# Will this change to a Trainium2 kernel pass its check?

The kernel runs 3 model parts in a row (internvit, dcn, santa) on the 8 cores of one Trainium2 chip. It is written with Tile and Bass and kept as a source tree under src/, which a build step joins into one file. The check builds it, runs it in the instruction-level simulator with the race detector on, and compares the outputs with a reference. The source before the change passes.

## The change

~~~diff
--- a/src/common/flow.py
+++ b/src/common/flow.py
@@ -18,8 +18,8 @@
         self.done, self.lanes, self.section, self.loads = done, lanes, section, {}
         for name, lane in lanes.items():
             setattr(self, name, lane)
-    def load(self, lane, sem, out, in_):
-        lane.eng.dma_start(out=out, in_=in_).then_inc(sem, 16)
+    def load(self, lane, sem, out, in_, **how):
+        lane.eng.dma_start(out=out, in_=in_, **how).then_inc(sem, 16)
         self.loads[sem] = self.loads.get(sem, 0) + 16
         return (sem, self.loads[sem], self.section)
     def finish(self, mark, *tensors):
--- a/src/common/stream.py
+++ b/src/common/stream.py
@@ -16,19 +16,23 @@
             if i == part:
                 return self.slot(key)[:, at : at + a * b].rearrange("p (a b) -> p a b", a=a)
             at += a * b
-    def issue(self, flow, upto, credit=None):
+    def issue(self, flow, upto, credit=None, fine=False):
         flow.sp.wait(credit)
         last = self.keys.index(upto)
         while self.next <= last:
             key = self.keys[self.next]
-            for part, (src, _) in enumerate(self.loads[key]):
-                self.marks[key] = flow.load(flow.sp, self.sems[self.slots[key]], self.view(key, part), src)
+            for part, (src, (a, b)) in enumerate(self.loads[key]):
+                out, sem = self.view(key, part), self.sems[self.slots[key]]
+                if not fine:
+                    self.marks[key] = flow.load(flow.sp, sem, out, src)
+                for i in range(a if fine else 0):
+                    self.marks[key] = flow.load(flow.sp, sem, out[:, i, :], src[:, i, :], max_dma_last_dim=512)
             flow.finish(self.marks[key], self.slot(key))
             self.next += 1
-    def behind_sends(self, flow, upto):
+    def behind_sends(self, flow, upto, **how):
         m = flow.pool.tick(flow.pool.eng.memset(self.beat[:], 0.0))
         flow.finish(m, self.beat)
-        self.issue(flow, upto, m)
+        self.issue(flow, upto, m, **how)
     def ready(self, lane, key):
         lane.wait(self.marks[key])
 
--- a/src/internvit/attend.py
+++ b/src/internvit/attend.py
@@ -22,8 +22,6 @@
         f.dve.wait(m)
         self.free[u] = f.dve.tick(nc.vector.tensor_reduce(v.mneg[:, s % 2, qb, 64:65], buf[:], AX.XY, ALU.max, negate=True))
         self.units += 1
-    def projected(self, f):
-        return (f.pe.sem, f.pe.n, f.pe.section)
     def max_row(self, f, s):
         half, h = STAGES[s]
         v, nc = self.v, self.k.nc
--- a/src/internvit/enter.py
+++ b/src/internvit/enter.py
@@ -6,19 +6,18 @@
 def run(k, v, att):
     pp = k.arena.pp
     with k.flows.section("vit_attention") as f:
-        k.stream.issue(f, "c0")
-        k.spid = k.nc.sync.partition_id()
+        k.stream.issue(f, "down3")
         turn, proj = Turn(k, f, v), Project(k, f, v)
         vbank = [pp[2][:, i, :].rearrange("p (b c) -> p b c", b=4) for i in range(2)]
+        rows_of_bias(k, f, v)
         turn.block(2)
         turn.block(3)
-        rows_of_bias(k, f, v)
         proj.lift()
         xa = [turn.out[i] for i in range(2, 4)]
         k0, q, k1 = pp[1][:, 0, :], pp[1][:, 1, :], pp[3][:, 0, :]
-        proj.heads(1, 0, k0, xa)
         turn.block(4)
         turn.block(5)
+        proj.heads(1, 0, k0, xa)
         proj.heads(0, 0, q, xa)
         turn.block(6)
         turn.block(7)
@@ -33,21 +32,21 @@
         f.pe.wait(proj.spreadable)
         proj.values(0, vbank[0], xa, 0)
         att.max_unit(f, 0, 0, [proj.done[1, 0, 0], proj.done[0, 0, 0], proj.done[1, 1, 0], proj.columns])
+        att.max_unit(f, 0, 1, [turned, proj.copied[1, 1]])
         proj.values(0, vbank[0], xa, 1)
-        att.max_unit(f, 0, 1, [turned, proj.copied[1, 1]])
+        att.max_unit(f, 0, 2)
         proj.values(1, vbank[1], xb, 0)
-        att.max_unit(f, 0, 2)
+        att.max_unit(f, 0, 3)
         proj.values(1, vbank[1], xb, 1)
-        att.max_unit(f, 0, 3)
-        f.pe.wait(proj.done[0, 0, 0], proj.copied[0, 0])
-        proj.heads(0, 1, q, xb)
-        proj.close(0, 1, q)
         att.max_row(f, 0)
         f.pe.wait(proj.done["v", 1], proj.done["v", 0])
-        projected = att.projected(f)
-        att.mixfree = [proj.copied[1, 0], proj.copied[0, 1]]
-        att.ready = {1: [proj.done[1, 0, 1], proj.done[0, 0, 1], proj.done[1, 1, 1]], 2: [proj.done[0, 1, 0]], 3: [proj.done[0, 1, 1]]}
-        att.stage(f, 0, True)
+        att.mixfree = [proj.copied[1, 0], None]
+        att.ready[1] = [proj.done[1, 0, 1], proj.done[0, 0, 1], proj.done[1, 1, 1]]
+        f.pe.wait(proj.done[0, 0, 0], proj.copied[0, 0])
+        half = lambda i: lambda: proj.heads(0, 1, q, xb, range(4 * i, 4 * i + 4))
+        att.stage(f, 0, True, between={5: [half(0)], 6: [half(1), lambda: proj.close(0, 1, q)]})
+        att.mixfree[1] = proj.copied[0, 1]
+        att.ready.update({2: [proj.done[0, 1, 0]], 3: [proj.done[0, 1, 1]]})
         att.stage(f, 1, True, v.mixa)
         att.stage(f, 2, True, v.mixa)
         last = att.read[att.blocks - 1]
@@ -55,8 +54,8 @@
         f.finish(att.exps[att.blocks - 1], pp[2])
         f.finish(att.row[3], v.qa, pp[0], pp[3])
         f.finish(last, pp[1], v.qa, v.ka, v.va, v.pT, k.c.ident)
-        f.finish(projected, v.xnT)
-        f.finish(att.read[0], v.srall, v.lift, k.c.invs, k.c.inv)
+        f.finish(proj.closed[0, 1], v.xnT)
+        f.finish(att.read[8], v.srall, v.lift, k.c.invs, k.c.inv)
         f.finish(proj.done[0, 1, 1], v.rsb, v.raw)
         f.finish(proj.done["v", 1], v.rscol)
         f.finish(proj.const, v.head, v.tail, k.c.rest, k.c.turn)
--- a/src/internvit/half_b.py
+++ b/src/internvit/half_b.py
@@ -16,7 +16,7 @@
 def run(k, v, m, att):
     pp = k.arena.pp
     with k.flows.section("vit_half_b") as f:
-        k.stream.behind_sends(f, "su0")
+        k.stream.behind_sends(f, "c1")
         xt, xb = prepare(k, f, v, m, pp[3][:, 1, :].bitcast(BF16).rearrange("p (k q) -> p k q", k=8))
         a = Half(k, f, v, m, "A", pp[0][:, 1, 0:128], f.dve)
         banks = [pair[:, 0, 0:256].rearrange("p (k q) -> p k q", k=4) for pair in (pp[0], pp[3])]
--- a/src/internvit/ln1.py
+++ b/src/internvit/ln1.py
@@ -14,28 +14,30 @@
     k.nc.scalar.preload_act_table_set(LOG_EXP)
     k.apid = k.nc.scalar.partition_id()
     xl = f.load(f.act, k.sems.own[0], v.xl[:], x[bass.ds(k.apid * P, P), :])
+    issued = f.act.tick(k.nc.scalar.copy(v.mr[:, 2:3], k.c.turn[:]))
+    f.finish(issued, k.c.turn)
     for i, n in enumerate(("g_a", "b_a")):
         f.load(f.act, k.sems.early, v.gb[:, i, :], ins[cfg.N + n].rearrange("(p j) -> p j", p=P))
     for b, n in enumerate("qkv"):
         e = f.load(f.act, k.sems.early, v.brow[0:1, b, :], ins[cfg.N + "b_" + n].rearrange("(o c) -> o c", o=1))
-    issued = f.act.tick(k.nc.scalar.copy(v.mr[:, 2:3], k.c.turn[:]))
-    f.finish(issued, k.c.turn)
     quarter(0)
+    f.sp.wait(issued)
     weights = [f.load(f.sp, k.sems.w[b], v.wraw[:, b], ins[cfg.N + "w_" + n].rearrange("(p j) c -> p j c", p=P)) for b, n in enumerate("qkv")]
     for mark in weights:
         f.finish(mark, v.wraw)
-    f.sp.wait(issued)
     for i in range(1, 4):
         quarter(i)
     f.finish(k.late.load(f, f.sp, k.sems.late), v.pk1)
     return xl, e, weights, issued
 def own_rows(k, v):
-    pairs = k.ins[cfg.N + "x"][0:384, :].rearrange("(n t) c -> t n c", t=2)
     x = k.ins[cfg.N + "x"]
+    pairs = x[0:384, :].rearrange("(n t) c -> t n c", t=2)
+    with k.flows.section("vit_first_loads") as f:
+        k.stream.issue(f, "up0")
     with k.flows.section("vit_own") as f:
-        pid = k.nc.gpsimd.partition_id()
+        k.spid = k.nc.sync.partition_id()
         for at, n, rows in ((0, 24, pairs[1]), (24, 24, pairs[0]), (48, 16, x[384:512, :]), (64, 64, x[512:1024, :])):
-            own = f.load(f.pool, k.sems.own[1], v.xo[at : at + n, :], rows[bass.ds(pid * n, n), :])
+            own = f.load(f.sp, k.sems.own[1], v.xo[at : at + n, :], rows[bass.ds(k.spid * n, n), :])
         f.finish(own, v.xo)
 def padding(k, v):
     with k.flows.section("vit_padding") as f:
@@ -46,12 +48,13 @@
         xl, e, weights, issued = start_loads(k, f, v)
         zeroed = f.dve.tick(nc.vector.memset(v.bsel[:], 0.0))
         f.finish(f.dve.tick(nc.vector.memset(v.lift[:], 0.0)), v.lift)
+        fixed_parts(k, f, v)
         warm(k, pp[1][:, 0, :], 16)
         turn = Turn(k, f, v)
         f.pe.wait(v.loaded[0])
         turn.block(0)
         turn.block(1)
-        warm(k, pp[1][:, 0, :], 24)
+        warm(k, pp[1][:, 0, :], 40)
         f.dve.wait(statistics_of(k, f, v.st6, v.xl, 2, xl))
         m = aggregate(k, f, [v.mr[:, 0:2]], [v.st6[:]])
         f.act.wait(m)
@@ -77,16 +80,15 @@
         f.finish(m, v.sr, v.mr, v.t9, v.lnv, v.xl, v.st6, c.eps6, pp[2])
         f.finish(t, c.ident, c.ones, pp[1])
         scale_weights(f, bsel, *weights)
-        fixed_parts(k, f, v)
         for b, pair in ((0, pp[0]), (1, pp[3])):
             f.finish(turn.out[b], v.xnT, pair)
 def fixed_parts(k, f, v):
-    for part, value, tensors in ((v.va[:, 0, :, 64:128], 1.0, ()), (v.va[:, 1, :, 0:64], 1.0, (v.va,)), (v.mneg[:], 0.0, (v.mneg,))):
+    parts = ((v.va[:, 0, :, 64:128], 1.0, ()), (v.va[:, 1, :, 0:64], 1.0, (v.va,)), (v.mneg[:], 0.0, (v.mneg,)))
+    parts += ((v.ka[64:128, :, :], 1.0, (v.ka,)), (v.qa[64:128, :, :], 0.0, (v.qa,)))
+    for part, value, tensors in parts:
         m = f.pool.tick(k.nc.gpsimd.memset(part, value))
         f.pool.wait(m)
         f.finish(m, *tensors)
-    for t, value in ((v.ka, 1.0), (v.qa, 0.0)):
-        f.finish(f.dve.tick(k.nc.vector.memset(t[64:128, :, :], value)), t)
 class Turn:
     def __init__(self, k, f, v):
         self.k, self.f, self.v = k, f, v
--- a/src/internvit/mlp.py
+++ b/src/internvit/mlp.py
@@ -7,7 +7,7 @@
     nc, pp = k.nc, k.arena.pp
     k.pid = nc.vector.partition_id()
     with k.flows.section("vit_mlp_a") as f:
-        k.stream.behind_sends(f, "sd0")
+        k.stream.behind_sends(f, "su2")
         nc.scalar.preload_act_table_set(GELU)
         b = Half(k, f, v, m, "B", pp[3][:, 1, 0:128], f.dve)
         up = Up(k, f, m, "A")
--- a/src/internvit/qkv.py
+++ b/src/internvit/qkv.py
@@ -23,7 +23,7 @@
         f.finish(m, v.ws, v.wraw, v.gain)
 class Project:
     def __init__(self, k, f, v):
-        self.k, self.f, self.v, self.done, self.copied = k, f, v, {}, {}
+        self.k, self.f, self.v, self.done, self.copied, self.closed = k, f, v, {}, {}, {}
         rows = v.srall[:].rearrange("p r c -> p (r c)")
         self.halves = [rows[:, cfg.HALF * h : cfg.HALF * (h + 1)].rearrange("p (n t) -> p t n", t=2) for h in range(2)]
     def rows(self, half, b):
@@ -59,7 +59,7 @@
         f, v, nc = self.f, self.v, self.k.nc
         s = slice(half * cfg.HALF, (half + 1) * cfg.HALF)
         f.pe.wait(self.const)
-        m = f.pe.tick(nc.tensor.matmul(bank, v.lift[:, P * i : P * (i + 1)], self.halves[half], start=False, stop=True))
+        m = self.closed[i, half] = f.pe.tick(nc.tensor.matmul(bank, v.lift[:, P * i : P * (i + 1)], self.halves[half], start=False, stop=True))
         out, a = (v.qa, v.ka)[i], slice(64, P)
         f.dve.wait(m, self.spreadable)
         self.done[i, half, 0] = f.dve.tick(nc.vector.tensor_mul(out[0:64, 0, s], bank[0:64, :], v.rsb[0:64, half, :]))
--- a/src/santa/mlp.py
+++ b/src/santa/mlp.py
@@ -7,7 +7,7 @@
 def run_up(k, s, b, c):
     pp, nc = k.arena.pp, k.nc
     with k.flows.section("santa_up") as f:
-        k.stream.behind_sends(f, "sd3")
+        k.stream.behind_sends(f, "sd3", fine=True)
         for p in (b, c):
             p.within(f)
         norm = Norm(k, f, s, spread(k, f, s, pp[2], b.evacuate), pp[2])
--- a/src/schedule.py
+++ b/src/schedule.py
@@ -24,8 +24,8 @@
 def internvit(k, line, v, m, d, s, att):
     ln1.statistics(k, v, lambda f, *ready: qkv.scale_weights(k, f, v, *ready))
     line.gather((v.srall[0 : ln1.ROWS], v.sr[0 : ln1.ROWS], "R p c -> S p R c"))
+    ln1.own_rows(k, v)
     enter.run(k, v, att)
-    ln1.own_rows(k, v)
     enter.to_owners(line, v.mixa, v.gotA)
     line.settle()
     half_b.run(k, v, m, att)
~~~

## Review

The diff changes Stream.issue so that a fine load is split into one transfer per index of a, and moves the last key of several issues. Following that hunk: how are slots, semaphores and marks set in src/common/stream.py, and does one semaphore serve several keys?

~~~text
$ cat -n src/common/stream.py | sed -n '1,60p'
1	class Stream:
2	    def __init__(self, tc, arena):
3	        self.arena = arena
4	        self.sems = [tc.alloc_semaphore(f"slot_{i}") for i in range(len(arena.ring))]
5	        self.keys, self.loads, self.slots, self.marks = [], {}, {}, {}
6	        self.next = 0
7	    def plan(self, loads, slots):
8	        for (key, parts), slot in zip(loads, slots, strict=True):
9	            self.keys.append(key)
10	            self.loads[key], self.slots[key] = parts, slot
11	    def slot(self, key):
12	        return self.arena.ring[self.slots[key]]
13	    def view(self, key, part=0):
14	        at = 0
15	        for i, (_, (a, b)) in enumerate(self.loads[key]):
16	            if i == part:
17	                return self.slot(key)[:, at : at + a * b].rearrange("p (a b) -> p a b", a=a)
18	            at += a * b
19	    def issue(self, flow, upto, credit=None):
20	        flow.sp.wait(credit)
21	        last = self.keys.index(upto)
22	        while self.next <= last:
23	            key = self.keys[self.next]
24	            for part, (src, _) in enumerate(self.loads[key]):
25	                self.marks[key] = flow.load(flow.sp, self.sems[self.slots[key]], self.view(key, part), src)
26	            flow.finish(self.marks[key], self.slot(key))
27	            self.next += 1
28	    def behind_sends(self, flow, upto):
29	        m = flow.pool.tick(flow.pool.eng.memset(self.beat[:], 0.0))
30	        flow.finish(m, self.beat)
31	        self.issue(flow, upto, m)
32	    def ready(self, lane, key):
33	        lane.wait(self.marks[key])
~~~

Stream keeps one semaphore per ring slot, so keys sharing a slot share a semaphore, and each mark comes from flow.load. The diff also edits Flow.load in src/common/flow.py. How are the counts, the section of a mark, waits and finishes handled there?

~~~text
$ cat -n src/common/flow.py | sed -n '1,75p'
1	from contextlib import contextmanager
2	ENGINES = ("pe", "act", "dve", "pool", "sp")
3	SETS = 3
4	class Lane:
5	    def __init__(self, eng, sem, section):
6	        self.eng, self.sem, self.section, self.n, self.seen = eng, sem, section, 0, {}
7	    def tick(self, ins):
8	        ins.then_inc(self.sem, 1)
9	        self.n += 1
10	        return (self.sem, self.n, self.section)
11	    def wait(self, *marks):
12	        for mark in marks:
13	            if mark is not None and mark[2] == self.section and self.seen.get(id(mark[0]), 0) < mark[1]:
14	                self.seen[id(mark[0])] = mark[1]
15	                self.eng.wait_ge(mark[0], mark[1])
16	class Flow:
17	    def __init__(self, done, lanes, section):
18	        self.done, self.lanes, self.section, self.loads = done, lanes, section, {}
19	        for name, lane in lanes.items():
20	            setattr(self, name, lane)
21	    def load(self, lane, sem, out, in_):
22	        lane.eng.dma_start(out=out, in_=in_).then_inc(sem, 16)
23	        self.loads[sem] = self.loads.get(sem, 0) + 16
24	        return (sem, self.loads[sem], self.section)
25	    def finish(self, mark, *tensors):
26	        self.done.setdefault(mark[:2], []).extend(t[:] for t in tensors)
27	    def end(self, *tensors, lanes=ENGINES):
28	        for name in lanes:
29	            if self.lanes[name].n:
30	                self.finish((self.lanes[name].sem, self.lanes[name].n), *tensors)
31	class Flows:
32	    def __init__(self, tc):
33	        nc = tc.nc
34	        self.tc, self.count = tc, 0
35	        self.engines = dict(pe=nc.tensor, act=nc.scalar, dve=nc.vector, pool=nc.gpsimd, sp=nc.sync)
36	        shared = dict(pool=tc.alloc_semaphore("pool"), sp=None)
37	        self.sems = [shared | {e: tc.alloc_semaphore(f"{e}{i}") for e in ENGINES[:3]} for i in range(SETS)]
38	    @contextmanager
39	    def section(self, name):
40	        sems = self.sems[self.count % SETS]
41	        self.count += 1
42	        done = {}
43	        flow = Flow(done, {e: Lane(self.engines[e], sems[e], self.count) for e in ENGINES}, self.count)
44	        with self.tc.tile_critical(name=name, done=done):
45	            yield flow
46	            for lane in flow.lanes.values():
47	                if lane.n:
48	                    done.setdefault((lane.sem, lane.n), [])
49	            for sem, n in flow.loads.items():
50	                done.setdefault((sem, n), [])
~~~

Flow counts restart per section, a wait is skipped unless the mark's section is the current one, and Lane pool shares one semaphore over SETS. Whether slot semaphores are cleared was not shown. Following stream.plan, ring, issue and behind_sends: which keys hold which slots, and where is each issue and ready?

~~~text
$ grep -rnE '\.plan\(|ring\b|stream\.|\.issue\(|behind_sends\(|tile_critical|own_rows|SLOTS|\bslots\b|\"sd|\"su|\"down|\"c0|fine' src
src/main.py:14:    for n in ("c0", "c1", "d1", "d2", "d3"):
src/internvit/config.py:16:    out += [(f"down{j}", [(rows("w_down")[:, 4 * j : 4 * j + 4, :], (4, D))]) for j in range(4)]
src/internvit/norm2.py:16:        w = [k.stream.view("wo0"), k.stream.view("wo1")]
src/internvit/feed.py:11:        w = [k.stream.view(f"up{g // 2 * 2 + i}") for i in range(2)]
src/internvit/feed.py:26:        w = k.stream.view(f"down{j // 4}")
src/internvit/mlp.py:10:        k.stream.behind_sends(f, "sd0")
src/internvit/mlp.py:19:                f.finish(o, v.gotB, k.stream.slot("wo0"), k.stream.slot("wo1"))
src/internvit/mlp.py:32:        f.finish(up.done[3], m.hA, *(k.stream.slot(f"up{j}") for j in range(4)))
src/internvit/mlp.py:40:        f.finish(done, m.hid, *(k.stream.slot(f"down{j}") for j in range(4)))
src/internvit/mlp.py:48:        f.finish(down(k, f, m, pp[3], up.out, range(3)), pp[3], k.stream.slot("down0"))
src/internvit/mlp.py:49:        f.finish(up.done[3], m.hB, *(k.stream.slot(f"up{j}") for j in range(4)))
src/internvit/half_b.py:19:        k.stream.behind_sends(f, "su0")
src/internvit/half_b.py:35:        f.finish(a.projected, k.stream.slot("wo0"), k.stream.slot("wo1"))
src/internvit/enter.py:9:        k.stream.issue(f, "c0")
src/internvit/ln1.py:32:def own_rows(k, v):
src/schedule.py:28:    ln1.own_rows(k, v)
src/schedule.py:74:def own_rows(s, m, half):
src/schedule.py:79:    line.to_first(own_rows(s, m, "A"))
src/schedule.py:80:    smlp.own_rows(k, s, m)
src/schedule.py:81:    line.to_first(own_rows(s, m, "B"))
src/dcn/config.py:6:    out = [(n, [(rows("w_" + n), (16, 256))]) for n in ("c0", "d1", "c1")]
src/dcn/cross0.py:20:        m = product(k, f, self.z[0], k.stream.view("c0"), self.rhs, 8)
src/dcn/cross0.py:32:        m = product(k, f, self.z[1], k.stream.view("d1"), self.rhs, 8)
src/dcn/cross0.py:41:    nc, w, out = k.nc, k.stream.view("d23", 0), []
src/dcn/cross0.py:69:        f.finish(down(k, f, m, pp[3], None, range(3, 6)), m.hid, pp[3], k.stream.slot("down0"), k.stream.slot("down1"))
src/dcn/cross0.py:70:        f.finish(z0, k.stream.slot("c0"))
src/dcn/cross0.py:71:        f.finish(z1, k.stream.slot("d1"))
src/dcn/cross0.py:76:        f.finish(shared, k.stream.slot("d23"), k.c.ident)
src/dcn/finish.py:15:    w3, out, r = k.stream.view("d23", 1), bank[0 : p.rows, 0:256], slice(0, p.rows)
src/dcn/finish.py:30:    f.finish(z, p.h2all, d.bn, d.bd3, k.c.ident, k.stream.slot("d23"))
src/dcn/finish.py:40:        f.finish(done, m.hid, pp[3], k.stream.slot("down3"))
src/dcn/finish.py:53:        f.finish(z, p.h2all, d.bn, d.bd3, k.stream.slot("d23"))
src/dcn/weights.py:5:    for key in ("c0", "d1"):
src/dcn/weights.py:6:        w = k.stream.view(key)
src/dcn/weights.py:7:        k.stream.ready(f.dve, key)
src/dcn/weights.py:9:        f.finish(m, k.stream.slot(key))
src/dcn/cross1.py:19:        self.z = product(k, f, self.z1, k.stream.view("c1"), lambda j: p.x1all[:, j // 2, j % 2, :], 16)
src/dcn/cross1.py:20:        f.finish(self.z, p.x1all, k.stream.slot("c1"))
src/dcn/cross1.py:68:        f.finish(done, m.hid, pp[3], k.stream.slot("down1"), k.stream.slot("down2"))
src/dcn/cross1.py:73:        f.finish(shared, k.stream.slot("d23"), k.c.ident)
(71 lines in all)
~~~

The 40 lines printed of 71 gave the internvit and dcn readers and placed part of the key lists in src/internvit/config.py and src/dcn/config.py, but not plan, ring or the santa side. Narrowed to those lines: where is the plan, and which santa lines use slots and keys?

~~~text
$ grep -rnE '\.plan\(|ring *=|\.ring|stream *=|Stream\(|def arena|class Arena|slots|santa.*loads|sems\.(own|early|w|late|part)|own *=|early *=|tile_critical|beat' src
src/main.py:17:    spec.update(internvit_w_up=(None, "hbm"), internvit_b_up=("hbm",), internvit_w_down=("hbm", None))
src/main.py:19:    spec.update(santa_w_up=COLS, santa_b_up=VEC, santa_w_down=(ALL8, None))
src/internvit/plan.py:39:    "beat": ([1], F32, 76128),
src/internvit/ln1.py:16:    xl = f.load(f.act, k.sems.own[0], v.xl[:], x[bass.ds(k.apid * P, P), :])
src/internvit/ln1.py:18:        f.load(f.act, k.sems.early, v.gb[:, i, :], ins[cfg.N + n].rearrange("(p j) -> p j", p=P))
src/internvit/ln1.py:20:        e = f.load(f.act, k.sems.early, v.brow[0:1, b, :], ins[cfg.N + "b_" + n].rearrange("(o c) -> o c", o=1))
src/internvit/ln1.py:24:    weights = [f.load(f.sp, k.sems.w[b], v.wraw[:, b], ins[cfg.N + "w_" + n].rearrange("(p j) c -> p j c", p=P)) for b, n in enumerate("qkv")]
src/internvit/ln1.py:30:    f.finish(k.late.load(f, f.sp, k.sems.late), v.pk1)
src/internvit/ln1.py:38:            own = f.load(f.pool, k.sems.own[1], v.xo[at : at + n, :], rows[bass.ds(pid * n, n), :])
src/schedule.py:67:    b_down = k.ins[santa.N + "b_down"]
src/schedule.py:69:    own = [(s.bd[:, P * i : P * i + P], b_down[bass.ds(k.spid * P + 1024 * i, P)]) for i in range(2)]
src/dcn/cross0.py:18:        own = f.dve.tick(nc.vector.tensor_copy(p.own[:].rearrange("p m (r q) -> p r m q", r=8), p.yT[:, :, bass.ds((k.pid % 4) * 2, 2), :]))
src/common/arena.py:13:class Arena:
src/common/arena.py:20:        self.ring = [self._at(f"ring{i}", [SLOT_BYTES // 2], BF16, RING_AT + i * SLOT_BYTES) for i in range(SLOTS)]
src/common/arena.py:21:        self.ring += [self._at(f"ring{SLOTS + i}", [SLOT_BYTES // 2], BF16, WORK_AT + LATE_AT + i * SLOT_BYTES) for i in range(LATE_SLOTS)]
src/common/arena.py:23:    def over_slots(self, layer, places, slot, n=1):
src/common/flow.py:44:        with self.tc.tile_critical(name=name, done=done):
src/common/stream.py:4:        self.sems = [tc.alloc_semaphore(f"slot_{i}") for i in range(len(arena.ring))]
src/common/stream.py:5:        self.keys, self.loads, self.slots, self.marks = [], {}, {}, {}
src/common/stream.py:7:    def plan(self, loads, slots):
src/common/stream.py:8:        for (key, parts), slot in zip(loads, slots, strict=True):
src/common/stream.py:10:            self.loads[key], self.slots[key] = parts, slot
src/common/stream.py:12:        return self.arena.ring[self.slots[key]]
src/common/stream.py:25:                self.marks[key] = flow.load(flow.sp, self.sems[self.slots[key]], self.view(key, part), src)
src/common/stream.py:29:        m = flow.pool.tick(flow.pool.eng.memset(self.beat[:], 0.0))
src/common/stream.py:30:        flow.finish(m, self.beat)
src/common/kernel.py:13:        self.stream = Stream(self.tc, self.arena)
src/setup.py:14:    k.sems = SimpleNamespace(x=some("x", 4), own=some("own", 2), w=some("w", 3), early=sem("early"), late=sem("late"), tail=sem("tail"), rows=sem("rows"))
src/setup.py:15:    k.stream.plan(vit.loads(ins) + dcn.loads(ins) + santa.loads(ins), SLOTS)
src/setup.py:16:    place, over = k.arena.place, k.arena.over_slots
src/setup.py:27:    k.stream.beat = v.beat
src/santa/down.py:17:    nc, pp, got, own = k.nc, k.arena.pp, (s.got0, s.got1)[i], []
src/build.py:67:        self.own = bound(n for n in self.tree.body if n not in self.drop)
~~~

Of src/santa the lines printed before gave only line 17 of down.py; run_up there now passes fine=True. Which lines under src/santa take views, slots, readiness or issues of the stream, and what key names do they use?

~~~text
$ grep -rnE 'stream|\"su|\"sd|f\"s[ud]|def loads|def weights|rows\(' src/santa
src/santa/down.py:5:    w = [k.stream.view(f"sd{j}") for j in range(4)]
src/santa/config.py:5:def loads(ins):
src/santa/config.py:7:    out = [(f"su{j}", [(rows("w_up")[:, 4 * j : 4 * j + 4, :], (4, 1024))]) for j in range(4)]
src/santa/config.py:8:    return out + [(f"sd{j}", [(rows("w_down")[:, 2 * j : 2 * j + 2, :], (2, 2048))]) for j in range(4)]
src/santa/mlp.py:10:        k.stream.behind_sends(f, "sd3")
src/santa/mlp.py:26:        f.finish(done, s.h, *(k.stream.slot(f"su{j}") for j in range(4)))
src/santa/mlp.py:28:def own_rows(k, s, vm):
src/santa/mlp.py:37:        f.finish(z, s.hid, *(k.stream.slot(f"sd{j}") for j in range(4)))
src/santa/mlp.py:38:def token_rows(k, s):
src/santa/up.py:30:    w = [k.stream.view(f"su{j}") for j in range(4)]
~~~

The lines showed santa plans su0 to su3 as (4, 1024) and sd0 to sd3 as (2, 2048), and that src/setup.py line 15 plans vit, dcn and santa loads over SLOTS. Hazards to decide: slot reuse inside one section, slots lying over live tiles, sd readiness in run_up. Which slot does each key take?

~~~text
$ cat -n src/setup.py | sed -n '1,60p'
1	from types import SimpleNamespace
2	from src.common.params import Pack
3	from src.dcn import config as dcn
4	from src.dcn import plan as dplan
5	from src.dcn.parts import PARTS, Part
6	from src.internvit import config as vit
7	from src.internvit import plan as vplan
8	from src.santa import config as santa
9	from src.santa import plan as splan
10	SLOTS = [*range(19), 0, 12, 9]
11	def setup(k):
12	    sem, ins = k.tc.alloc_semaphore, k.ins
13	    some = lambda name, n: [sem(f"{name}{i}") for i in range(n)]
14	    k.sems = SimpleNamespace(x=some("x", 4), own=some("own", 2), w=some("w", 3), early=sem("early"), late=sem("late"), tail=sem("tail"), rows=sem("rows"))
15	    k.stream.plan(vit.loads(ins) + dcn.loads(ins) + santa.loads(ins), SLOTS)
16	    place, over = k.arena.place, k.arena.over_slots
17	    v, m, d, s = place("vit", vplan.ENTER), place("mlp", vplan.MLP), place("dcn", dplan.PLACES), place("santa", splan.PLACES)
18	    more = [(d, place("dcn2", dplan.LATER)), (d, over("dcn3", dplan.OVER_UP, 2, 4)), (d, over("dcn4", dplan.OVER_C0, 10)), (d, over("dcn5", dplan.OVER_H2, 2, 4)), (d, over("dcn6", dplan.OVER_WO, 1))]
19	    more += [(s, place("santa2", splan.OVER_Y)), (s, over("santa3", splan.OVER_UP, 2, 4))]
20	    more += [(s, over(f"santa_{n}", places, n)) for n, places in splan.OVER_SLOTS.items()]
21	    for layer, tensors in more:
22	        vars(layer).update(vars(tensors))
23	    for n in ("y2a", "y2b", "every2a", "every2b"):
24	        setattr(s, n, [getattr(s, n + i) for i in "01"])
25	    d.parts = [Part(d, *p) for p in PARTS]
26	    s.every0, s.every1 = ({p: getattr(s, n + p) for p in parts} for n, parts in (("every0", "AB"), ("every1", "ABC")))
27	    k.stream.beat = v.beat
28	    v.xs = [getattr(v, f"xs{i}") for i in range(4)]
29	    k.late = Pack(k, vit.LATE, v.pk1, v.cols1, v.cols1b)
30	    k.tail = Pack(k, dcn.COLUMNS + santa.COLUMNS, d.pk2, d.cols2)
31	    return v, m, d, s
32	def arrivals(v, m, d, s):
33	    parts = [getattr(p, n) for n in ("yT", "x1all", "d2got", "stall", "h2all") for p in d.parts]
34	    return [v.srall, v.gotA, v.gotB, *(getattr(m, n + h) for n in "hg" for h in "AB"), *parts, s.st3all, s.yall, *s.every0.values(), *s.every1.values(), s.got0, s.got1, *s.every2a, *s.every2b]
~~~

SLOTS has 22 entries; its last three reuse 0, 12 and 9. If vit.loads gives ten keys and dcn.loads four, su3 takes 17 and sd0 to sd3 take 18, 0, 12, 9, so su3 and sd0 would now be issued inside santa_up. Following line 30 of src/santa/up.py: does its reader wait for su3 there?

~~~text
$ cat -n src/santa/up.py | sed -n '1,60p'
1	from src.santa import config as cfg
2	from src.common.norm import aggregate, inverse_root
3	from src.common.types import ACT, ALU, GELU, P
4	def spread(k, f, s, bank, beside):
5	    nc, c = k.nc, k.c
6	    m = aggregate(k, f, [s.mv[0:96, b, :] for b in range(2)], [s.st3all[0:96, :, b, :] for b in range(2)])
7	    r = inverse_root(k, f, s.rs[0:96], s.mv[0:96, :, 1], c.eps5[0:96], m)
8	    nc.scalar.preload_act_table_set(GELU)
9	    beside()
10	    f.pe.wait(m, r)
11	    for i in range(2):
12	        for b in range(2):
13	            col = s.mv[0:96, b, 0:1] if i == 0 else s.rs[0:96, b : b + 1]
14	            ins = nc.tensor.matmul(bank[:, i, 96 * b : 96 * b + 96], col.broadcast_to([96, P]), c.identf[0:96, 0:96], start=b == 0, stop=b == 1, skip_group_check=True)
15	    return f.pe.tick(ins)
16	class Norm:
17	    def __init__(self, k, f, s, spread, rows):
18	        self.k, self.f, self.s, self.spread, self.rows, self.h = k, f, s, spread, rows, []
19	    def block(self, j):
20	        k, f, s, nc, n = self.k, self.f, self.s, self.k.nc, len(self.h)
21	        t = s.tt[:, n % 4, :]
22	        f.dve.wait(self.spread, self.h[n - 4] if n > 3 else None)
23	        m = f.dve.tick(nc.vector.tensor_tensor(t, s.yall[:, j % 2, j // 2, :], self.rows[:, 0, 0:192], ALU.subtract))
24	        f.dve.wait(m)
25	        m = self.last = f.dve.tick(nc.vector.tensor_tensor(t, t, self.rows[:, 1, 0:192], ALU.mult))
26	        f.act.wait(m)
27	        self.h.append(f.act.tick(nc.scalar.activation(s.h[:, j, :], t, ACT.Identity, bias=k.tail.col(cfg.N + "b_m", j), scale=k.tail.col(cfg.N + "g_m", j))))
28	def up(k, f, s, norm, banks, between):
29	    nc = k.nc
30	    w = [k.stream.view(f"su{j}") for j in range(4)]
31	    order = [*range(0, 16, 2), *range(1, 16, 2)]
32	    def mul(m, j):
33	        return nc.tensor.matmul(banks[m // 2][:, m % 2, 0:192], w[j // 4][:, j % 4, m * P : (m + 1) * P], s.h[:, j, :], start=j == order[0] and m % 2 == 0, stop=j == order[-1], skip_group_check=True)
34	    for n, j in enumerate(order[:12]):
35	        norm.block(j)
36	        for work in between.get(n, ()):
37	            work()
38	        f.pe.wait(norm.h[n])
39	        for m in range(8):
40	            mul(m, j)
41	    for j in order[12:]:
42	        norm.block(j)
43	    for bank in range(4):
44	        for m in (2 * bank, 2 * bank + 1):
45	            for n, j in enumerate(order[12:], 12):
46	                f.pe.wait(norm.h[n])
47	                ins = mul(m, j)
48	        done = f.pe.tick(ins)
49	        f.act.wait(done)
50	        for m in (2 * bank, 2 * bank + 1):
51	            out = f.act.tick(nc.scalar.activation(s.hid[:, m, :], banks[bank][:, m % 2, 0:192], ACT.Gelu_apprx_tanh, bias=k.tail.col(cfg.N + "b_up", m)))
52	    return out, done
~~~

The stream lines printed from src/santa hold no ready call; src/santa/mlp.py itself has not been read yet. Following the diff hunk at run_up: in which section are su0 to su3 read after behind_sends, and what orders the matrix engine behind the loads?

~~~text
$ cat -n src/santa/mlp.py | sed -n '1,50p'
1	import concourse.bass as bass
2	from src.dcn.rows import turn_own
3	from src.common.pe import turn
4	from src.common.types import BF16, P
5	from src.santa.down import down
6	from src.santa.up import Norm, spread, up
7	def run_up(k, s, b, c):
8	    pp, nc = k.arena.pp, k.nc
9	    with k.flows.section("santa_up") as f:
10	        k.stream.behind_sends(f, "sd3")
11	        for p in (b, c):
12	            p.within(f)
13	        norm = Norm(k, f, s, spread(k, f, s, pp[2], b.evacuate), pp[2])
14	        banks = [pp[i // 2][:, i % 2, :].rearrange("p (m q) -> p m q", m=2) for i in range(4)]
15	        between = {2: [b.turn], 3: [c.statistics, b.statistics], 5: [c.keep, b.keep]}
16	        between[10] = [lambda: b.total(b.kept), lambda: c.total(c.kept), b.hidden, c.hidden]
17	        hid, done = up(k, f, s, norm, banks, between)
18	        blocks = s.yall[:].rearrange("p m r t -> p (m r) t")
19	        for i in range(2):
20	            m = f.dve.tick(nc.vector.tensor_copy(s.res[:, i : i + 1, :], blocks[:, bass.ds((k.pid % 2) * 8 + k.pid // 2 + 4 * i, 1), :]))
21	        f.finish(m, s.res, s.yall)
22	        f.finish(norm.last, pp[2], s.mv, s.st3all)
23	        f.finish(norm.h[15], s.tt, s.rs, k.c.eps5)
24	        f.finish(hid, pp[0], pp[1], s.hid, k.tail.cols)
25	        f.finish(c.summed, pp[3])
26	        f.finish(done, s.h, *(k.stream.slot(f"su{j}") for j in range(4)))
27	        f.end(k.c.identf, k.c.ident, lanes=("pe",))
28	def own_rows(k, s, vm):
29	    with k.flows.section("vit_rows") as f:
30	        f.finish(turn_own(k, f, vm.y0B, vm.y0rB, s.every0["B"], k.arena.pp[2][:, 0, :]), k.arena.pp[2])
31	def run_down(k, s, i):
32	    pp = k.arena.pp
33	    with k.flows.section(f"santa_down{i}") as f:
34	        z, out = down(k, f, s, i, [pp[j // 2][:, j % 2, :] for j in range(4)])
35	        for m in out:
36	            f.finish(m, pp[0], pp[1])
37	        f.finish(z, s.hid, *(k.stream.slot(f"sd{j}") for j in range(4)))
38	def token_rows(k, s):
39	    pp, nc = k.arena.pp, k.nc
40	    with k.flows.section("santa_tokens") as f:
41	        for n in range(4):
42	            b, g = n // 2, n % 2
43	            bank = pp[n // 2][:, n % 2, :].bitcast(BF16)[0:96, :]
44	            blocks = [s.yall[:, j % 2, j // 2, 96 * b : 96 * b + 96] for j in range(8 * g, 8 * g + 8)]
45	            t = f.pe.tick(turn(k, [bank[:, P * i : P * i + P] for i in range(8)], blocks))
46	            lane, copy = ((f.dve, nc.vector.tensor_copy), (f.act, nc.scalar.copy))[n % 2]
47	            lane.wait(t)
48	            m = lane.tick(copy(s.every1["A"][0:96, b, 1024 * g : 1024 * g + 1024], bank))
49	            f.finish(m, s.every1["A"], pp[0], pp[1])
50	        f.finish(t, s.yall, k.c.ident)
~~~

In santa_up, up() reads view su3 at src/santa/up.py line 33 behind the spread's m, r (line 10) and norm.h (lines 38, 46), and no stream wait appears there. Open: does another issue or ready line, among those cut from the earlier list, load or await su3 between mlp_a and santa_up, or wait through marks?

~~~text
$ grep -rnE '\.issue\(|behind_sends\(|stream\.ready|\.marks|wait_ge|def stage|def heads|between|def loads|c1.*d1|d23\"|wo0\"|f\"wo|out = \[\(|out \+= |run_up\(|mlp\.run|half_b\.run' src
src/main.py:14:    for n in ("c0", "c1", "d1", "d2", "d3"):
src/internvit/config.py:12:def loads(ins):
src/internvit/config.py:14:    out = [(f"wo{j}", [(rows("w_o")[:, 4 * j : 4 * j + 4, :], (4, D))]) for j in range(2)]
src/internvit/config.py:15:    out += [(f"up{j}", [(rows("w_up")[:, 4 * (j % 2) : 4 * (j % 2) + 4, D * (j // 2) : D * (j // 2) + D], (4, D))]) for j in range(4)]
src/internvit/config.py:16:    out += [(f"down{j}", [(rows("w_down")[:, 4 * j : 4 * j + 4, :], (4, D))]) for j in range(4)]
src/internvit/norm2.py:16:        w = [k.stream.view("wo0"), k.stream.view("wo1")]
src/internvit/mlp.py:10:        k.stream.behind_sends(f, "sd0")
src/internvit/mlp.py:19:                f.finish(o, v.gotB, k.stream.slot("wo0"), k.stream.slot("wo1"))
src/internvit/half_b.py:19:        k.stream.behind_sends(f, "su0")
src/internvit/half_b.py:35:        f.finish(a.projected, k.stream.slot("wo0"), k.stream.slot("wo1"))
src/internvit/enter.py:9:        k.stream.issue(f, "c0")
src/internvit/attend.py:84:    def stage(self, f, s, ahead, before=None, between=None, late=0):
src/internvit/attend.py:96:            for work in (between or {}).get(kb, ()):
src/internvit/qkv.py:52:    def heads(self, i, half, bank, xt, blocks=range(cfg.KB)):
src/schedule.py:31:    half_b.run(k, v, m, att)
src/schedule.py:64:    smlp.run_up(k, s, *others)
src/schedule.py:84:    smlp.run_down(k, s, 0)
src/schedule.py:90:    smlp.run_down(k, s, 1)
src/dcn/config.py:3:COLUMNS = [N + n for n in ("b_c0", "b_c1", "b_d1", "b_d2")]
src/dcn/config.py:4:def loads(ins):
src/dcn/config.py:6:    out = [(n, [(rows("w_" + n), (16, 256))]) for n in ("c0", "d1", "c1")]
src/dcn/config.py:7:    return out + [("d23", [(rows("w_d2"), (2, 1024)), (rows("w_d3"), (8, 256))])]
src/dcn/cross0.py:41:    nc, w, out = k.nc, k.stream.view("d23", 0), []
src/dcn/cross0.py:76:        f.finish(shared, k.stream.slot("d23"), k.c.ident)
src/dcn/finish.py:15:    w3, out, r = k.stream.view("d23", 1), bank[0 : p.rows, 0:256], slice(0, p.rows)
src/dcn/finish.py:30:    f.finish(z, p.h2all, d.bn, d.bd3, k.c.ident, k.stream.slot("d23"))
src/dcn/finish.py:53:        f.finish(z, p.h2all, d.bn, d.bd3, k.stream.slot("d23"))
src/dcn/weights.py:7:        k.stream.ready(f.dve, key)
src/dcn/cross1.py:73:        f.finish(shared, k.stream.slot("d23"), k.c.ident)
src/common/flow.py:15:                self.eng.wait_ge(mark[0], mark[1])
src/common/stream.py:5:        self.keys, self.loads, self.slots, self.marks = [], {}, {}, {}
src/common/stream.py:25:                self.marks[key] = flow.load(flow.sp, self.sems[self.slots[key]], self.view(key, part), src)
src/common/stream.py:26:            flow.finish(self.marks[key], self.slot(key))
src/common/stream.py:28:    def behind_sends(self, flow, upto):
src/common/stream.py:31:        self.issue(flow, upto, m)
src/common/stream.py:33:        lane.wait(self.marks[key])
src/santa/config.py:5:def loads(ins):
src/santa/config.py:7:    out = [(f"su{j}", [(rows("w_up")[:, 4 * j : 4 * j + 4, :], (4, 1024))]) for j in range(4)]
src/santa/mlp.py:7:def run_up(k, s, b, c):
src/santa/mlp.py:10:        k.stream.behind_sends(f, "sd3")
(46 lines in all)
~~~

No other issue or ready of su3 appears: src/santa/config.py lines 7 and 8 and dcn's four keys put su3 after su2, so santa_up loads it, and the complete src/santa stream list has no ready. Following tile_critical in flow.py and the race detector: what do the libraries check for an unordered or uninitialised read?

~~~text
$ grep -rnE '[Rr]ace [Cc]ondition|race_detect|RaceDetect|data race|uninit|def tile_critical|unwritten' lib/concourse
(library or docs, not printed)
~~~

The grep pointed to lib/concourse/timeline_sim.py lines 176 and 192, where an uninitialised-read check is a configuration field beside the race detection. Following those lines: which of the two checks, the uninitialised read or the race detector, fires first on one read?

~~~text
$ cat -n lib/concourse/timeline_sim.py | sed -n '166,235p'
(library or docs, not printed)
~~~

The lines did not show which of the two checks fires first on one read. Left open is the vit_attention reordering, where proj.heads(0, 1) moves into stage 0 and mixfree[1] is None. Following def stage in attend.py line 84: where does stage 0 run those works and use mixfree and ready?

~~~text
$ cat -n src/internvit/attend.py | sed -n '28,107p'
28	        half, h = STAGES[s]
29	        v, nc = self.v, self.k.nc
30	        u = self.units % 2
31	        buf = self.maxbufs[u][:, 0, :]
32	        f.pe.wait(self.free[u], self.free[1 - u])
33	        for qb in range(4):
34	            ins = nc.tensor.matmul(buf[0:72, qb * P : (qb + 1) * P], v.mneg[:, s % 2, qb, :], self.k.c.ident[:], start=True, stop=True)
35	        m = self.rowed = f.pe.tick(ins)
36	        f.dve.wait(m)
37	        self.free[u] = self.row[s] = f.dve.tick(nc.vector.tensor_copy(v.qa[64:65, h, half * cfg.HALF : (half + 1) * cfg.HALF], buf[64:65, 0:512]))
38	        self.units += 1
39	    def score(self, f, s, kb):
40	        half, h = STAGES[s]
41	        v, nc = self.v, self.k.nc
42	        n = self.blocks
43	        f.pe.wait(self.row[s], self.exps.get(n - 2))
44	        bank = self.scorebanks[n % 2]
45	        m = f.pe.tick(nc.tensor.matmul(bank, v.ka[:, h, kb * P : (kb + 1) * P], v.qa[:, h, half * cfg.HALF : (half + 1) * cfg.HALF], start=True, stop=True))
46	        f.act.wait(m, self.read.get(n - RING))
47	        self.exps[n] = f.act.tick(nc.scalar.activation(v.pT[:, n % RING, :], bank, ACT.Exp, scale=cfg.SCALE))
48	        self.blocks += 1
49	    def mix(self, f, s, kb):
50	        h = STAGES[s][1]
51	        v, nc = self.v, self.k.nc
52	        n = self.blocks - 1 - (self.last - kb)
53	        f.pe.wait(self.exps[n], self.mixfree[s % 2] if kb == 0 else None)
54	        self.read[n] = f.pe.tick(nc.tensor.matmul(self.mixbanks[s % 2], v.va[:, h, kb, :], v.pT[:, n % RING, :], start=kb == 0, stop=kb == 7))
55	    def invert(self, f, s, step):
56	        h = STAGES[s][1]
57	        v, nc = self.v, self.k.nc
58	        a, z = slice(64 * h, 64 * h + 64), slice(64 - 64 * h, P - 64 * h)
59	        rc = v.rc[a, :]
60	        if step == 0:
61	            f.act.wait(self.summed[s])
62	            self.log = f.act.tick(nc.scalar.activation(rc, self.mixbanks[s % 2][z, :], ACT.Ln))
63	        else:
64	            f.act.wait(self.log)
65	            self.inverse = f.act.tick(nc.scalar.activation(rc, rc, ACT.Exp, scale=-1.0))
66	    def divide(self, f, s, out):
67	        h = STAGES[s][1]
68	        v, nc = self.v, self.k.nc
69	        a = slice(64 * h, 64 * h + 64)
70	        f.dve.wait(self.inverse, self.summed[s])
71	        halves = lambda ap: ap.rearrange("p (t n) -> p t n", t=2)
72	        mix, rc = halves(self.mixbanks[s % 2][a, :]), halves(v.rc[a, :])
73	        if STAGES[s][0]:
74	            pieces = [(out[a, :].rearrange("p (n t) -> p t n", t=2), lambda ap: ap)]
75	        else:
76	            cores = out[a, :].rearrange("p (s q) -> p s q", s=8)
77	            by_core = lambda t: lambda ap: ap[:, t, 0:192].rearrange("p (s q) -> p s q", s=8)
78	            rest = lambda ap: ap[:, :, 192:256].rearrange("p t (s q) -> p s q t", s=8)
79	            pieces = [(cores[:, :, 0:24], by_core(1)), (cores[:, :, 24:48], by_core(0))]
80	            pieces.append((cores[:, :, 48:64].rearrange("p s (q t) -> p s q t", t=2), rest))
81	        for to, part in pieces:
82	            ins = nc.vector.tensor_mul(to, part(mix), part(rc))
83	        self.mixfree[s % 2] = f.dve.tick(ins)
84	    def stage(self, f, s, ahead, before=None, between=None, late=0):
85	        if before is not None:
86	            self.invert(f, s - 1, 0)
87	        for kb in range(cfg.KB):
88	            self.last = kb
89	            self.score(f, s, kb)
90	            if before is not None and kb == 0:
91	                self.invert(f, s - 1, 1)
92	            if ahead and kb in UNITS_AT:
93	                self.max_unit(f, s + 1, UNITS_AT.index(kb), self.ready.get(s + 1, ()))
94	            if before is not None and kb == late:
95	                self.divide(f, s - 1, before)
96	            for work in (between or {}).get(kb, ()):
97	                work()
98	            if kb == cfg.KB - 1 and ahead:
99	                self.max_row(f, s + 1)
100	            if kb:
101	                self.mix(f, s, kb - 1)
102	        self.mix(f, s, cfg.KB - 1)
103	        self.summed[s] = self.read[self.blocks - 1]
~~~

Stage 0 runs the works of kb 5 and 6 after that kb's score, and uses mixfree[0] alone; mixfree[1] is set before stage 1, and ready[2] before stage 1 asks for it. Which banks the mixbanks of Attend are, and so whether q shares one, was not read. The hazard of su3 in santa_up stays unguarded on the lines read. Which failure does the check report?

## Verdict

1. SLOTS (setup.py 10, 15) and the key lists in the three config.py files give d23 slot 13, su0 to su3 slots 14 to 17, sd0 slot 18. half_b now stops at c1 and mlp_a at su2, so santa_up issues su3 and sd0 to sd3.
2. Before, mlp_a issued through sd0. su3 was finished in that section (stream.py 26), and the section order of tile_critical likely held santa_up back until it had landed.
3. Now the load and the reads of su3 share santa_up. up.py 33 reads w[3] for j 12 to 15; the PE waits at 38 and 46 are norm.h. No line lists stream.ready under src/santa, and finish records its marks in done (flow.py 26) without a wait on a lane. Slot 17's semaphore is not awaited by PE.
4. fine=True splits su3 into four transfers; flow.load adds 16 for each, so the last mark counts all. This adds no wait.
5. sd0 to sd3 are read in run_down, a later section; closed as far as read.
6. Attention: mixfree[1] and ready[2] are set before their uses (attend.py 53, 93). Bank sharing of q, the moved memsets and the own[1] loads on SP remain open, weighed lower.
7. The weightiest risk is su3: DMA writes against PE reads with no order. An uninitialised-read report is possible, a race report likelier.

Forecast: data race.

## The check

~~~text
tile_stack_internvit_dcn_santa.py: 37 modules, 1722 lines
E   concourse.bass_interp.WorkerRaceCondition: Worker process crashed during simulation: 1 (exit code 1), 2 (exit code 1), 3 (exit code 1), 4 (exit code 1), 5 (exit code 1), 7 (exit code 1), 8 (exit code 1)
E   Worker 2 raised bass_rust.RaceCondition: Single-core race (core 1)
E   READ(timed_kernel/ring17_111) without proper synchronization with prior op WRITE(timed_kernel/ring17_111) that updates slot_17 to 16, but this READ only waited on slot_17 >= 0. The prior op is SDMA packets on HWDGE queue of SP (qSPDynamicHW) engines 0,1,2,3,4,5,6,7,8,9,10,11,12,13,14,15 (#48 on engine 0).
E   Prior Instruction I-3459 :  SP DMACopy wait:S[x2]>=16 out=[dt.bfloat16@timed_kernel/ring17_111_set:[[4096, 128], [256, 4], [1, 256]]] in=[dt.bfloat16@santa_w_up_set+1572864:[[1024, 128], [256, 4], [1, 256]]] queue=qSPDynamicHW mode=Copy oob_is_err=True cce_op=AluOpType.bypass single_packet=False ant_dge_precooked=True  update:S[slot_17]+=16 layer=timed_kernel
E   Current Instruction I-3594 :  PE Matmult wait:S[act0]>=29 out=[dt.float32@pp0_set:[[1024, 128], [1, 192]]] in=[dt.bfloat16@timed_kernel/santa_8_h_260_set+2304:[[3072, 128], [1, 192]], dt.bfloat16@timed_kernel/ring17_111_set:[[4096, 128], [1, 128]]] start_tensor_calc=False stop_tensor_calc=False tile_size=(128, 128) tile_position=(0, 0)  layer=timed_kernel
E   Prior WRITE AP: PhysicalAccessPattern(ap=[[4096, 128], [256, 4], [1, 256]], offset=0, dtype=dt.bfloat16, dynamic_ap_info=None, memref='timed_kernel/ring17_111', memsetref='timed_kernel/ring17_111_set', shape_register=None, bass_ap=None)
E   Current READ AP: PhysicalAccessPattern(ap=[[4096, 128], [1, 128]], offset=0, dtype=dt.bfloat16, dynamic_ap_info=None, memref='timed_kernel/ring17_111', memsetref='timed_kernel/ring17_111_set', shape_register=None, bass_ap=None)
E   Shadow view of prior WRITE:1539
E   Shadow view of current READ:1657
E   Prior Instruction Traceback:
E     File "test_sim_stack_internvit_dcn_santa.py", line 1161, in test_tile_stack_internvit_dcn_santa
E       _rtest()
E     File "test_sim_stack_internvit_dcn_santa.py", line 867, in test_tile_stack_internvit_dcn_santa
E       _ret = tile_stack_internvit_dcn_santa_kernel(tc, ins, outs)
E     File "src/main.py:23, in tile_stack_internvit_dcn_santa_kernel
E       schedule__run(k)
E     File "src/schedule.py:22, in schedule__run
E       schedule__dcn(k, line, m, d, s)
E     File "src/schedule.py:64, in schedule__dcn
E       santa_mlp__run_up(k, s, *others)
E     File "src/santa/mlp.py:10, in santa_mlp__run_up
E       k.stream.behind_sends(f, "sd3", fine=True)
E     File "src/common/stream.py:35, in behind_sends
E       self.issue(flow, upto, m, **how)
E     File "src/common/stream.py:29, in issue
E       self.marks[key] = flow.load(flow.sp, sem, out[:, i, :], src[:, i, :], max_dma_last_dim=512)
E     File "src/common/flow.py:22, in load
E       lane.eng.dma_start(out=out, in_=in_, **how).then_inc(sem, 16)
E   Current Instruction Traceback:
E     File "test_sim_stack_internvit_dcn_santa.py", line 1161, in test_tile_stack_internvit_dcn_santa
E       _rtest()
E     File "test_sim_stack_internvit_dcn_santa.py", line 867, in test_tile_stack_internvit_dcn_santa
E       _ret = tile_stack_internvit_dcn_santa_kernel(tc, ins, outs)
E     File "src/main.py:23, in tile_stack_internvit_dcn_santa_kernel
E       schedule__run(k)
E     File "src/schedule.py:22, in schedule__run
E       schedule__dcn(k, line, m, d, s)
E     File "src/schedule.py:64, in schedule__dcn
E       santa_mlp__run_up(k, s, *others)
E     File "src/santa/mlp.py:17, in santa_mlp__run_up
...
E     File "src/santa/up.py:33, in mul
E       return nc.tensor.matmul(banks[m // 2][:, m % 2, 0:192], w[j // 4][:, j % 4, m * common_types__P : (m + 1) * common_types__P], s.h[:, j, :], start=j == order[0] and m % 2 == 0, stop=j == order[-1], skip_group_check=True)
E   caused by RuntimeError: in instruction I-3594: OpDebugInfo(OpDebugInfoData { op_name: None, tensorizer_id: None, filename: Some("tile_stack_internvit_dcn_santa.py"), lineno: Some(1528), bass_funcname: Some("santa_up__up.<locals>.mul"), kernel_name: Some("test_tile_stack_internvit_dcn_santa:timed_kernel"), 
E   (The other workers' errors are in this exception's `raised`, and on stderr.)
1 failed
~~~

## Finding the cause

The check reported RaceCondition: PE matmul I-3594 (up.py 33) reads ring17 having waited on slot_17 >= 0, against the SP DMA I-3459 that updates it to 16. The same kind of hole could exist for c0 and d23, whose issue also moved. Following dcn/weights.py line 7: in which sections do readers of those keys run?

~~~text
$ grep -rnE 'weights\.|from src.dcn.weights|section\(|product\(k' src
src/internvit/mlp.py:9:    with k.flows.section("vit_mlp_a") as f:
src/internvit/mlp.py:43:    with k.flows.section("vit_up_b") as f:
src/internvit/mlp.py:82:    with k.flows.section("vit_total_A") as f:
src/internvit/mlp.py:90:    with k.flows.section("vit_total_B") as f:
src/internvit/half_b.py:18:    with k.flows.section("vit_half_b") as f:
src/internvit/enter.py:8:    with k.flows.section("vit_attention") as f:
src/internvit/ln1.py:35:    with k.flows.section("vit_first_loads") as f:
src/internvit/ln1.py:37:    with k.flows.section("vit_own") as f:
src/internvit/ln1.py:43:    with k.flows.section("vit_padding") as f:
src/internvit/ln1.py:47:    with k.flows.section("vit_statistics") as f:
src/schedule.py:35:    vmlp.first(k, v, m, lambda f: weights.fold(k, f), lambda f: small_loads(k, f, d, s))
src/schedule.py:68:    weights.load_columns(k, f, d)
src/schedule.py:70:    f.finish(weights.load_rows(k, f, d, *own), s.bd)
src/dcn/cross0.py:7:def product(k, f, bank, w, rhs, n):
src/dcn/cross0.py:20:        m = product(k, f, self.z[0], k.stream.view("c0"), self.rhs, 8)
src/dcn/cross0.py:32:        m = product(k, f, self.z[1], k.stream.view("d1"), self.rhs, 8)
src/dcn/cross0.py:58:    with k.flows.section("dcn_first") as f:
src/dcn/cross0.py:59:        const = weights.columns(k, f, d, pp[0][:, 0, :].bitcast(BF16))
src/dcn/finish.py:35:    with k.flows.section("dcn_tokens") as f:
src/dcn/finish.py:56:    with k.flows.section("dcn_rows") as f:
src/dcn/cross1.py:19:        self.z = product(k, f, self.z1, k.stream.view("c1"), lambda j: p.x1all[:, j // 2, j % 2, :], 16)
src/dcn/cross1.py:57:    with k.flows.section("dcn_second_a") as f:
src/dcn/cross1.py:78:    with k.flows.section("dcn_others") as f:
src/common/flow.py:39:    def section(self, name):
src/common/consts.py:19:    with k.flows.section("consts") as f:
src/santa/down.py:18:    with k.flows.section(f"santa_reduce{i}") as f:
src/santa/mlp.py:9:    with k.flows.section("santa_up") as f:
src/santa/mlp.py:29:    with k.flows.section("vit_rows") as f:
src/santa/mlp.py:33:    with k.flows.section(f"santa_down{i}") as f:
src/santa/mlp.py:40:    with k.flows.section("santa_tokens") as f:
~~~

Along with the section list, the wait that already exists is a model for a cure. Following dcn/weights.py line 7: how does the reader await c0 and d1 there, and on which lane?

~~~text
$ cat -n src/dcn/weights.py | sed -n '1,12p'
1	from src.dcn import config as cfg
2	from src.common.types import ALU, P
3	def fold(k, f):
4	    nc = k.nc
5	    for key in ("c0", "d1"):
6	        w = k.stream.view(key)
7	        k.stream.ready(f.dve, key)
8	        m = f.dve.tick(nc.vector.tensor_add(w[:, 0:8, :], w[:, 0:8, :], w[:, 8:16, :]))
9	        f.finish(m, k.stream.slot(key))
10	def load_columns(k, f, d):
11	    f.finish(k.tail.load(f, f.sp, k.sems.tail), d.pk2)
12	def load_rows(k, f, d, *more):
~~~

Those lines showed weights.fold run from schedule.py 35 through vmlp.first, likely in vit_mlp_a, after half_b loads c0 and d1; it calls ready on the vector lane. The product readers lie in dcn sections, and dcn_first is a later one by schedule.py. The same call form takes a lane and a key. Does such a wait on the matrix lane clear su3?

The message names a read of ring17 by PE matmul I-3594 (src/santa/up.py line 33) that waited on slot_17 >= 0, against the SP DMA I-3459 that raises slot_17 to 16 (stream.py line 29, from santa/mlp.py line 10). ring17 is slot 17, the slot of su3. The change ends the issue of vit_mlp_a at su2 instead of sd0, so su3 is first issued inside santa_up. finish records the marks in done and adds no wait to a lane of this section, and the PE waits at up.py lines 38 and 46 are on norm.h. The matmuls for j 12 to 15 read w[3] in the same section with no wait on slot_17. The fine form splits su3 into four DMAs of 16 each, so the last mark is slot_17 >= 64, and nothing in up() awaits it.

~~~diff
--- a/src/santa/up.py
+++ b/src/santa/up.py
@@ -36,6 +36,7 @@
         for work in between.get(n, ()):
             work()
         f.pe.wait(norm.h[n])
+        k.stream.ready(f.pe, f"su{j // 4}")
         for m in range(8):
             mul(m, j)
     for j in order[12:]:
~~~

PE will wait for slot_17 >= 64 before its first matmul with su3, at j 12. For su0 to su2 the marks belong to an earlier section, so Lane.wait emits nothing. The race on ring17 should be gone, and the kernel likely passes, though another fault hidden behind this one is possible.

~~~text
tile_stack_internvit_dcn_santa.py: 37 modules, 1723 lines
Relative error of output 0 in the simulator: 2.665e-03
Relative error of output 1 in the simulator: 4.486e-03
Relative error of output 2 in the simulator: 5.110e-03
1 passed
~~~

## Why

The change ends the vit_mlp_a issue at su2 where it used to end at sd0, so behind_sends in santa_up (src/santa/mlp.py) now issues su3, whose slot is ring17. In that same section PE reads su3 at src/santa/up.py line 33, and up() held no wait on slot_17. The run reported RaceCondition: PE matmul I-3594 read ring17 having waited on slot_17 >= 0, while SP DMA I-3459 raises slot_17 to 16. Adding k.stream.ready(f.pe, ...) to the first loop of up() made the check pass; no run tried the fine split apart from the moved issue. In these runs, su3 loaded and read within santa_up failed without a ready on PE and passed with one, while the source before the change loaded it in the earlier vit_mlp_a and passed without one.

Read before the verdict: src/common/stream.py:1-60, src/common/flow.py:1-75, src/setup.py:1-60, src/santa/up.py:1-60, src/santa/mlp.py:1-50, lib/concourse/timeline_sim.py:166-235, src/internvit/attend.py:28-107.
